# Will this change to a Trainium2 kernel pass its check?

The kernel runs 3 model parts in a row (dino, conformer, roberta) on the 8 cores of one Trainium2 chip. It is written with Tile and Bass and kept as a source tree under src/, which a build step joins into one file. The check builds it, runs it in the instruction-level simulator with the race detector on, and compares the outputs with a reference. The source before the change passes.

## The change

~~~diff
--- a/src/common/columns.py
+++ b/src/common/columns.py
@@ -9,11 +9,13 @@
             self.at[each] = self.total
             self.total += n
         self.pitch = self.total + self.total % 2
-    def load(self, rows, engine, source=lambda name, ap: ap[:].rearrange("(m p) -> m p", p=P)):
+    def copies(self, rows, source=lambda name, ap: ap[:].rearrange("(m p) -> m p", p=P)):
         self.rows = rows
-        for name, n in self.names.items():
-            dst = self.rows[self.at[name] : self.at[name] + n, :]
-            engine.dma_start(out=dst, in_=source(name, self.layer.ins[name]))
+        dst = lambda name: self.rows[self.at[name] : self.at[name] + self.names[name], :]
+        return [(dst(name), source(name, self.layer.ins[name])) for name in self.names]
+    def load(self, rows, engine, **source):
+        for dst, src in self.copies(rows, **source):
+            engine.dma_start(out=dst, in_=src)
     def rows_shape(self):
         return [self.total, self.width]
     def turn(self, bank):
@@ -34,9 +36,8 @@
 class FreeRows:
     def __init__(self, layer, names, rows, pick):
         self.layer, self.names, self.rows, self.pick = layer, names, rows, pick
-    def load(self, engine):
-        for i, name in enumerate(self.names):
-            engine.dma_start(out=self.rows[i : i + 1, :], in_=self.layer.ins[name][:].unsqueeze(0))
+    def copies(self):
+        return [(self.rows[i : i + 1, :], self.layer.ins[name][:].unsqueeze(0)) for i, name in enumerate(self.names)]
     def make_pick(self):
         self.layer.nc.gpsimd.memset(self.pick[:], 0.0)
         diagonal(self.layer.nc, self.pick[:], pattern=[[-1, len(self.names)], [0, P]])
--- a/src/common/stream.py
+++ b/src/common/stream.py
@@ -89,4 +89,9 @@
                 self.tc.add_manual_dep(section, earlier.ins.name, SYNC, reason="leave room for exchanges")
     def burst_to(self, key, **how):
         self.burst(self.left(key), **how)
+    def aside(self, copies, *tiles):
+        ring = self.ring[0].sem
+        with self.tc.tile_critical(done={(ring, 16 * len(copies)): [*tiles]}):
+            for dst, src in copies:
+                self.tc.nc.sync.dma_start(out=dst, in_=src).then_inc(ring, 16)
 
--- a/src/conformer/layer.py
+++ b/src/conformer/layer.py
@@ -10,9 +10,9 @@
 from src.conformer.norm import Turn, finish_moments
 from src.conformer.params import load_small, make_constants, make_halves, more_taps, turn_block, turn_vectors
 from src.conformer.traffic import open_early, share_tokens
-def prefetch(c, engine, after):
+def prefetch(c, after):
     make_constants(c)
-    load_small(c, engine)
+    load_small(c)
     c.burst_to("k", NT // 2 - 1, depth=3, after=after)
 def begin_mlp(c, stage, name, h, part, x, gain, bias):
     c.enter(stage)
--- a/src/conformer/params.py
+++ b/src/conformer/params.py
@@ -13,16 +13,15 @@
     if name == "taps":
         return ap[:, :].rearrange("j (m p) -> (j m) p", p=P)
     return ap[:].rearrange("(m p) -> m p", p=P)
-def load_small(c, engine):
-    c.columns = [Columns(c, names, f"block{i}") for i, names in enumerate(BLOCKS)]
+def load_small(c):
+    c.columns, copies = [Columns(c, names, f"block{i}") for i, names in enumerate(BLOCKS)], []
     for i in (0, 2, 1):
         rows = c.at("vectors").tile(c.columns[i].rows_shape(), BF16, name=f"rows{i}")
-        c.columns[i].load(rows, engine, row_source)
+        copies += c.columns[i].copies(rows, row_source)
         c.columns[i].make(c.at("vectors"))
     c.rot_in = c.at("vectors").tile([P, 2, 64], BF16, name="rot_in")
-    for i, name in enumerate(("cos", "sin")):
-        engine.dma_start(out=c.rot_in[:, i, :], in_=c.ins[name][:, :])
-    c.free.load(engine)
+    copies += [(c.rot_in[:, i, :], c.ins[name][:, :]) for i, name in enumerate(("cos", "sin"))]
+    c.stream.aside(copies + c.free.copies(), *(block.rows for block in c.columns), c.rot_in, c.free.rows)
 def make_constants(c):
     nc, n = c.nc, len(ALONG_FREE)
     c.swap = c.at("const").tile([P, P], BF16, name="swap")
--- a/src/main.py
+++ b/src/main.py
@@ -34,7 +34,7 @@
         dino_stages.mlp(dino, got_all)
         dino_stages.down(dino)
         program.const.more()
-        conformer_stages.prefetch(conformer, program.nc.scalar, after=dino.last_hidden)
+        conformer_stages.prefetch(conformer, after=dino.last_hidden)
         with tc.manual_schedule():
             conformer_stages.mlp_1(conformer, dino.rows[:, 0:1024], beside=lambda: dino_stages.finish(dino))
             conformer_stages.attention(conformer)
--- a/src/roberta/params.py
+++ b/src/roberta/params.py
@@ -18,14 +18,14 @@
         return self.k.arena.region(region).tile(shape, BF16, name=name, at=first + at)
     def load(self, eng):
         ins, whole = self.k.ins, lambda name, ap: ap[:, :]
-        self.qkv.load(self._slab(1, self.qkv.rows_shape(), "qkv_rows"), eng, whole)
+        self.qkv.load(self._slab(1, self.qkv.rows_shape(), "qkv_rows"), eng, source=whole)
         self.raw = BroadcastRows(self.k, self._slab(0, [P, 4, D], "raw"))
         self.raw.load(0, 3, ins["b_o"][0:1, :])
-        self.norms.load(self._slab(1, self.norms.rows_shape(), "norm_rows", 1024), eng, whole)
+        self.norms.load(self._slab(1, self.norms.rows_shape(), "norm_rows", 1024), eng, source=whole)
         for p, name in ((0, "b_a"), (32, "b_m"), (64, "g_a"), (96, "g_m")):
             self.raw.load(p, 0, ins[name][:, :])
         in_chunks = lambda name, ap: ap[:, :].rearrange("l (c m) -> (l c) m", m=P)
-        self.up.load(self._slab(1, self.up.rows_shape(), "up_rows", 3072), eng, in_chunks)
+        self.up.load(self._slab(1, self.up.rows_shape(), "up_rows", 3072), eng, source=in_chunks)
     def add_raw_rows(self):
         self.raw.load(0, 0, self.k.ins["b_down"][:, :], ALU.add)
         self.raw.load(32, 0, self.k.ins["b_o"][1:NL, :], ALU.add)
~~~

## Review

Nothing has been read yet beyond the change itself, which moves small parameter loads from the scalar engine into a critical section on nc.sync that counts a ring semaphore. The question for this look: how does src/common/stream.py set up its ring, its semaphores and its bursts?

~~~text
$ cat -n src/common/stream.py | sed -n '1,80p'
1	from collections import deque
2	from dataclasses import dataclass
3	from math import prod
4	from src.common.names import BF16, P
5	from src.common.sync import SYNC, Count, Waits, follow
6	@dataclass
7	class Load:
8	    key: tuple
9	    place: tuple
10	    shape: list
11	    pieces: list
12	    uses: int = 0
13	    tile: object = None
14	    issued: int = 0
15	def k_tiles(src, per, first=0, n=None):
16	    src = src.rearrange("(k p) n -> p k n", p=P)
17	    n = src.shape[1] if n is None else n
18	    return [(lambda t, k=k: t[:, k : k + per], src[:, first + k : first + k + per]) for k in range(0, n, per)]
19	class Stream:
20	    SEMS = 5
21	    def __init__(self, program):
22	        self.tc, self.arena = program.tc, program.arena
23	        self.queue, self.loads, self.holds = deque(), {}, {}
24	        self.sent, self.held = [], None
25	        self.ring = [Count(program, f"stream{i}") for i in range(self.SEMS)]
26	    def feed(self, loads):
27	        for load in loads:
28	            assert load.key not in self.loads, load.key
29	            self.loads[load.key] = load
30	            self.queue.extend((load, i) for i in range(len(load.pieces)))
31	    def left(self, key):
32	        return max((i for i, (load, _) in enumerate(self.queue) if load.key == key), default=-1) + 1
33	    def amount(self, quarters):
34	        n = 0
35	        while quarters > 0:
36	            load, _ = self.queue[n]
37	            quarters -= prod(load.shape) * 2 // len(load.pieces) >> 18
38	            n += 1
39	        return n
40	    def use(self, key, piece=None):
41	        load = self.loads[key]
42	        assert load.issued > (len(load.pieces) - 1 if piece is None else piece), f"{key} is used before its issue"
43	        if load.uses:
44	            load.uses -= 1
45	        return load.tile
46	    def tile(self, key):
47	        return self.loads[key].tile
48	    def _next(self):
49	        load, i = self.queue.popleft()
50	        if i == 0:
51	            old = self.holds.get(load.place)
52	            assert old is None or not old.uses, f"{load.key} comes before {old.key} has been used up"
53	            self.holds[load.place] = load
54	            region, at = load.place
55	            name = "_".join(str(part) for part in load.key)
56	            load.tile = self.arena.region(region).tile(load.shape, BF16, name=name, at=at)
57	        load.issued = i + 1
58	        part, src = load.pieces[i]
59	        return dict(out=part(load.tile), in_=src() if callable(src) else src)
60	    def hold(self, inst):
61	        self.held = inst
62	    def go(self, n, depth=None, after=None, reason="leave room for instructions and exchanges"):
63	        for i in range(n):
64	            dma = self.tc.nc.sync.dma_start(**self._next())
65	            room = depth(i) if callable(depth) else depth
66	            if room and len(self.sent) >= room:
67	                follow(self.tc, dma, self.sent[-room], reason)
68	            for first in (after, self.held):
69	                if first is not None and (room is None or i < room or first is self.held):
70	                    follow(self.tc, dma, first, reason)
71	            self.sent.append(dma)
72	    def go_to(self, key, **how):
73	        self.go(self.left(key), **how)
74	    def burst(self, n, depth, after=None):
75	        pieces = [(self.queue[0][0], self._next()) for _ in range(n)]
76	        ends = [(self.ring[i % self.SEMS], 16 * (i // self.SEMS + 1)) for i in range(n)]
77	        last = {(load.key, sem): count for (load, _), (sem, count) in zip(pieces, ends)}
78	        done = {(sem.sem, count): [self.tile(key)] for (key, sem), count in last.items()}
79	        with self.tc.tile_critical(done=done) as section:
80	            waits = Waits(self.tc.nc.sync)
~~~

Lines 25 and 76 show a ring of five Count objects and burst thresholds starting at 16 for each burst; lines 1 to 80 did not show the increments or a reset. The question for this look: what do the last lines of burst do with the counts, and does anything clear them?

~~~text
$ cat -n src/common/stream.py | sed -n '79,95p'
79	        with self.tc.tile_critical(done=done) as section:
80	            waits = Waits(self.tc.nc.sync)
81	            for i, (_, how) in enumerate(pieces):
82	                room = depth(i) if callable(depth) else depth
83	                for earlier in (i - room, i - self.SEMS):
84	                    if earlier >= 0:
85	                        waits.reach(*ends[earlier])
86	                self.tc.nc.sync.dma_start(**how).then_inc(ends[i][0].sem, 16)
87	        for earlier in (after, self.held):
88	            if earlier is not None:
89	                self.tc.add_manual_dep(section, earlier.ins.name, SYNC, reason="leave room for exchanges")
90	    def burst_to(self, key, **how):
91	        self.burst(self.left(key), **how)
~~~

In burst, lines 76 to 91 raise ring semaphores by 16 per copy with no clear inside it. The question for this look: which lines of src/ use bursts, rings, critical sections and semaphores, and does any clear a count?

~~~text
$ grep -rnE 'burst|\.ring|tile_critical|semaphore|sem_clear|clear|SEMS|manual_schedule|Stream\(' src
src/main.py:38:        with tc.manual_schedule():
src/main.py:44:        with tc.manual_schedule():
src/dino/layer.py:29:    with k.tc.manual_schedule(engines={ENG.PE, ENG.Activation, ENG.DVE, ENG.SP}):
src/dino/layer.py:44:    with k.tc.manual_schedule(engines={ENG.PE}):
src/dino/project.py:59:    k.stream.burst(n, depth=lambda i: 2 if i < 7 else 3 if i < 21 else 5, after=k.chunk_stored)
src/dino/project.py:131:    with k.tc.manual_schedule():
src/dino/attention.py:103:    with k.tc.tile_critical(name="attention", done=done):
src/common/sync.py:12:        self.sem, self.n = program.semaphore(name), 0
src/common/sync.py:48:        with self.program.tc.tile_critical(name=name, done=self.done):
src/common/stream.py:20:    SEMS = 5
src/common/stream.py:25:        self.ring = [Count(program, f"stream{i}") for i in range(self.SEMS)]
src/common/stream.py:74:    def burst(self, n, depth, after=None):
src/common/stream.py:76:        ends = [(self.ring[i % self.SEMS], 16 * (i // self.SEMS + 1)) for i in range(n)]
src/common/stream.py:79:        with self.tc.tile_critical(done=done) as section:
src/common/stream.py:83:                for earlier in (i - room, i - self.SEMS):
src/common/stream.py:90:    def burst_to(self, key, **how):
src/common/stream.py:91:        self.burst(self.left(key), **how)
src/common/exchange.py:10:        assert len(set(sems)) == len(sems), "two semaphores of one name"
src/common/exchange.py:26:        self.blocks, self.ring = [*blocks], ring_length(blocks)
src/common/exchange.py:32:        n = len(block.sems) if self.cc else self.ring
src/common/program.py:18:        self.stream = Stream(self)
src/common/program.py:22:    def semaphore(self, name):
src/common/program.py:24:            self.sems[name] = self.tc.alloc_semaphore(name)
src/common/program.py:57:    def burst_to(self, *key, **how):
src/common/program.py:58:        self.stream.burst_to((self.name, *key), **how)
src/roberta/layer.py:59:    k.burst_to("w_o", 0, 0, depth=2, after=after)
src/roberta/start.py:12:    k.burst(10)
src/roberta/plan.py:54:    def burst(self, quarters, **how):
src/roberta/steps.py:30:            "w": lambda: k.burst(n, after=k.last_pe),
src/conformer/layer.py:16:    c.burst_to("k", NT // 2 - 1, depth=3, after=after)
~~~

The diff passes dino.last_hidden and drops program.nc.scalar in src/main.py, whose surrounding order has not been seen. The question for this look: what stands before and after the conformer prefetch in program order?

~~~text
$ cat -n src/main.py | sed -n '1,70p'
1	import contextlib
2	from src.common.arena import Row
3	from src.common.program import Layer, Program
4	from src.conformer import config as conformer_config, layer as conformer_stages, plan as conformer_plan
5	from src.dino import config as dino_config, layer as dino_stages, plan as dino_plan
6	from src.roberta import config as roberta_config, layer as roberta_stages, plan as roberta_plan
7	STAGES = (*dino_plan.STAGES, *conformer_plan.STAGES, *roberta_plan.STAGES)
8	PLAN = (
9	    Row("shared", 0, 2560, STAGES[0], STAGES[-1]),
10	    *dino_plan.REGIONS, *dino_plan.BANKS,
11	    *conformer_plan.REGIONS, *conformer_plan.BANKS,
12	    *roberta_plan.REGIONS, *roberta_plan.BANKS,
13	)
14	BLOCKS = (
15	    dino_plan.FIRST_BLOCK, dino_plan.SECOND_BLOCK, conformer_plan.EARLY_BLOCK, conformer_plan.LATE_BLOCK, roberta_plan.BLOCK
16	)
17	def input_shard_spec():
18	    specs = {
19	        "dino": dino_config.input_shard_spec(),
20	        "conformer": conformer_config.input_shard_spec(),
21	        "roberta": roberta_config.input_shard_spec(),
22	    }
23	    return {f"{layer}_{name}": axes for layer, spec in specs.items() for name, axes in spec.items()}
24	def tile_stack_dino_conformer_roberta_b_kernel(tc, ins, outs):
25	    with contextlib.ExitStack() as stack:
26	        program = Program(tc, ins, outs, stack, STAGES, PLAN, BLOCKS)
27	        dino = Layer(program, "dino", outs[0])
28	        conformer = conformer_plan.Conformer(program, "conformer", outs[1])
29	        roberta = roberta_plan.Roberta(program, "roberta", outs[2])
30	        dino.feed(dino_plan.loads(dino))
31	        conformer.feed(conformer_plan.loads(conformer))
32	        roberta.feed(roberta_plan.loads(roberta))
33	        got_all = dino_stages.attention(dino)
34	        dino_stages.mlp(dino, got_all)
35	        dino_stages.down(dino)
36	        program.const.more()
37	        conformer_stages.prefetch(conformer, program.nc.scalar, after=dino.last_hidden)
38	        with tc.manual_schedule():
39	            conformer_stages.mlp_1(conformer, dino.rows[:, 0:1024], beside=lambda: dino_stages.finish(dino))
40	            conformer_stages.attention(conformer)
41	            conformer_stages.convolution(conformer)
42	            conformer_stages.mlp_2(conformer, ahead=lambda after: roberta_stages.prefetch(roberta, after))
43	        roberta_stages.begin(roberta, conformer.x_next, conformer.x_there)
44	        with tc.manual_schedule():
45	            roberta_stages.layers(roberta, beside=lambda: conformer_stages.finish(conformer))
46	        roberta_stages.finish(roberta)
47	        program.exchange.close()
~~~

The diff rewrites load_small in src/conformer/params.py so that copies are gathered first and issued last, after the block columns are made. The question for this look: what do the tiles, the BLOCKS table, and the readers turn_block and turn_vectors look like there?

~~~text
$ cat -n src/conformer/params.py | sed -n '1,80p'
1	from src.common.columns import Columns, FreeRows
2	from src.common.constants import diagonal
3	from src.common.elementwise import scale
4	from src.common.names import ALU, BF16, F32, P
5	from src.conformer.config import D, NT, Q_SCALE, QT, TAPS
6	BLOCKS = (
7	    (("g_f1", 8), ("b_f1", 8)),
8	    (("b_q", 8), ("b_k", 8), ("g_a", 8), ("b_a", 8), ("g_c", 8), ("b_c", 8), ("b_pw1", 16), ("g_dw", 8), ("b_dw", 8)),
9	    (("b_f1up", QT), ("g_f2", 8), ("b_f2", 8), ("b_f2up", QT), ("taps", TAPS * NT)),
10	)
11	ALONG_FREE = ("b_f1down", "b_v", "b_o", "b_pw2", "b_f2down", "g_out", "b_out")
12	def row_source(name, ap):
13	    if name == "taps":
14	        return ap[:, :].rearrange("j (m p) -> (j m) p", p=P)
15	    return ap[:].rearrange("(m p) -> m p", p=P)
16	def load_small(c, engine):
17	    c.columns = [Columns(c, names, f"block{i}") for i, names in enumerate(BLOCKS)]
18	    for i in (0, 2, 1):
19	        rows = c.at("vectors").tile(c.columns[i].rows_shape(), BF16, name=f"rows{i}")
20	        c.columns[i].load(rows, engine, row_source)
21	        c.columns[i].make(c.at("vectors"))
22	    c.rot_in = c.at("vectors").tile([P, 2, 64], BF16, name="rot_in")
23	    for i, name in enumerate(("cos", "sin")):
24	        engine.dma_start(out=c.rot_in[:, i, :], in_=c.ins[name][:, :])
25	    c.free.load(engine)
26	def make_constants(c):
27	    nc, n = c.nc, len(ALONG_FREE)
28	    c.swap = c.at("const").tile([P, P], BF16, name="swap")
29	    nc.gpsimd.memset(c.swap[:], 0.0)
30	    for base in (-64, 64):
31	        diagonal(nc, c.swap[:], base)
32	    rows, pick = c.at("vectors").tile([n, D], BF16, name="free_rows"), c.at("pick").tile([n, n, P], BF16, name="pick")
33	    c.free = FreeRows(c, ALONG_FREE, rows, pick)
34	    c.free.make_pick()
35	def turn_block(c, i):
36	    c.columns[i].turn_and_store(c.psum1(f"rowsT{i}", BF16))
37	def make_halves(c):
38	    n = len(ALONG_FREE)
39	    c.pick_half = c.at("half").tile([n, n, P], BF16, name="pick_half")
40	    scale(c.nc, c.pick_half[:], c.free.pick[:], 0.5)
41	def scaled(c, cols, factor, name):
42	    out = c.at("const").tile([P, cols.shape[1]], F32, name=name)
43	    scale(c.nc, out[:], cols, factor)
44	    return out
45	def turn_rotary(c):
46	    nc, pool = c.nc, c.at("const")
47	    twice = pool.tile([P, 2, 2, 64], BF16, name="rot_twice")
48	    nc.vector.tensor_copy(twice[:], c.rot_in[:].unsqueeze(2).broadcast_to([P, 2, 2, 64]))
49	    c.cosT, c.sinT = pool.tile([P, P], BF16, name="cosT"), pool.tile([P, P], BF16, name="sinT")
50	    turned = c.psum1("rotT", BF16)
51	    for i in range(2):
52	        nc.tensor.transpose(turned[:, i * P : (i + 1) * P], twice[:, i, :, :].rearrange("p a b -> p (a b)"), c.const.ident[:])
53	    nc.vector.tensor_copy(c.cosT[:], turned[:, 0:P])
54	    scale(nc, c.sinT[0:64, :], turned[0:64, P : 2 * P], -1.0)
55	    nc.vector.tensor_copy(c.sinT[64:P, :], turned[64:P, P : 2 * P])
56	def turn_vectors(c):
57	    turn_block(c, 1)
58	    turn_rotary(c)
59	    c.neg_bq = scaled(c, c.vec("b_q", 0, NT), -Q_SCALE, "neg_bq")
60	    c.half_gate_bias = scaled(c, c.vec("b_pw1", NT, NT), 0.5, "half_gate_bias")
61	def more_taps(c, n):
62	    for i in range(c.taps_made, min(c.taps_made + n, TAPS * NT)):
63	        c.nc.vector.tensor_scalar(c.diag[:, i, :], c.const.ident[:], c.vec("taps", i), 0.5, ALU.mult, ALU.mult)
64	    c.taps_made = min(c.taps_made + n, TAPS * NT)
~~~

Line 76 of src/common/stream.py counts the thresholds from zero on every burst; no line of src/ with clear appeared, and docs/ has not been searched. The question for this look: which docs pages describe tile_critical and its done thresholds?

~~~text
$ grep -rnE 'tile_critical|done=' docs
(library or docs, not printed)
~~~

The diff changes the signature of Columns.load and replaces FreeRows.load with FreeRows.copies in src/common/columns.py. The question for this look: which lines of src/ call load, prefetch or load_small, and would any positional call break?

~~~text
$ grep -rnE '\.load\(|Columns\(|FreeRows\(|prefetch\(|load_small|turn_block\(|turn_vectors\(|last_hidden|\.stream\b' src
src/main.py:37:        conformer_stages.prefetch(conformer, program.nc.scalar, after=dino.last_hidden)
src/main.py:42:            conformer_stages.mlp_2(conformer, ahead=lambda after: roberta_stages.prefetch(roberta, after))
src/dino/params.py:28:    k.vec, k.ffn_vec = Columns(k, LATER, "later"), Columns(k, FFN, "ffn")
src/dino/params.py:30:        block.load(k.at("const").tile(block.rows_shape(), BF16, name=f"{block.name}_rows"), k.nc.gpsimd)
src/dino/params.py:33:def turn_vectors(k, bank):
src/dino/project.py:56:def prefetch(k):
src/dino/project.py:59:    k.stream.burst(n, depth=lambda i: 2 if i < 7 else 3 if i < 21 else 5, after=k.chunk_stored)
src/dino/project.py:67:        raw_q, raw_k = (k.stream.tile(("dino", "raw_qk"))[:, i] for i in range(2))
src/dino/project.py:68:        raw_v = k.stream.tile(("dino", "raw_v"))
src/dino/project.py:107:            "lp": lambda: prefetch(k),
src/dino/plan.py:5:from src.common.stream import Load, k_tiles
src/dino/attention.py:96:        sec.side.do(*turn_vectors(k, k.side_ps[:].bitcast(BF16)))
src/dino/attention.py:147:        own_x, woA, woB, ls_row = (k.stream.tile(("dino", n)) for n in ("own_x", "woA", "woB", "ls_row"))
src/dino/ln1.py:13:        k.stream.go(1)
src/dino/gate_up.py:28:            k.last_hidden = shifted_multiply(nc, hid, up[:, at : at + m], k.ffn_vec("b_up", f), act[:, at : at + m])
src/dino/gate_up.py:47:    follow(k.tc, first, k.last_hidden, "DVE is busy with LN2 and the first hidden tiles before")
src/common/program.py:6:from src.common.stream import Stream
src/common/program.py:18:        self.stream = Stream(self)
src/common/program.py:34:        self.ex, self.stream = program.exchange, program.stream
src/common/program.py:50:        self.stream.feed(loads)
src/common/program.py:52:        return self.stream.use((self.name, *key), piece)
src/common/program.py:54:        return self.stream.left((self.name, *key))
src/common/program.py:56:        self.stream.go_to((self.name, *key), **how)
src/common/program.py:58:        self.stream.burst_to((self.name, *key), **how)
src/roberta/params.py:10:        self.qkv = Columns(k, per_layer(("b_q", "b_k", "b_v")), "qkv", [slice(P * c, P * (c + 1)) for c in range(4)], DL)
src/roberta/params.py:12:        self.norms = Columns(k, per_layer(NORMS), "norms", ktiles, D)
src/roberta/params.py:13:        self.up = Columns(k, [("b_up", NL * KF)], "up")
src/roberta/params.py:21:        self.qkv.load(self._slab(1, self.qkv.rows_shape(), "qkv_rows"), eng, whole)
src/roberta/params.py:23:        self.raw.load(0, 3, ins["b_o"][0:1, :])
src/roberta/params.py:24:        self.norms.load(self._slab(1, self.norms.rows_shape(), "norm_rows", 1024), eng, whole)
src/roberta/params.py:26:            self.raw.load(p, 0, ins[name][:, :])
src/roberta/params.py:28:        self.up.load(self._slab(1, self.up.rows_shape(), "up_rows", 3072), eng, in_chunks)
src/roberta/params.py:30:        self.raw.load(0, 0, self.k.ins["b_down"][:, :], ALU.add)
src/roberta/params.py:31:        self.raw.load(32, 0, self.k.ins["b_o"][1:NL, :], ALU.add)
src/roberta/layer.py:56:def prefetch(k, after):
src/roberta/layer.py:58:    k.params.load(k.nc.gpsimd)
src/roberta/layer.py:63:    k.stream.hold(there)
src/roberta/plan.py:5:from src.common.stream import Load, k_tiles
src/roberta/plan.py:55:        self.stream.go(self.stream.amount(quarters), **how)
src/roberta/ffn.py:55:        line.when_filled(last, *(k.stream.tile(("roberta", "w_up", self.layer, s)) for s in range(4)), k.y_T)
(62 lines in all)
~~~

Both Conformer columns and src/roberta/params.py callers fit the new signatures, and src/main.py line 37 has the sole prefetch caller of the conformer; the docs listing pointed to programming-models/02-tile.md lines 118 to 160. The question for this look: what happens to counts shared by two sections, and does a section wait for outstanding increments of an earlier one?

~~~text
$ cat -n docs/trainium-docs/programming-models/02-tile.md | sed -n '114,168p'
(library or docs, not printed)
~~~

Line 24 of src/common/program.py keeps its semaphores by name, and ring[0] is the same object in aside and in every burst. The question for this look: which docs lines state limits or race rules for semaphore values or outstanding DMAs on one semaphore?

~~~text
$ grep -rnE '[Ss]emaphore race|maximum value|max(imum)? semaphore|semaphore.*(overflow|limit|32767|65535|511|255)|two DMAs.*semaphore|same semaphore' docs
(library or docs, not printed)
~~~

src/main.py line 2 imports from src/common/arena.py, and the copies write tiles of regions named vectors whose placement was not shown. The question for this look: how does src/common/arena.py place tiles, and what does region.tile do at each placement and stage?

~~~text
$ cat -n src/common/arena.py | sed -n '1,80p'
1	from dataclasses import dataclass, replace
2	from math import prod
3	from src.common.names import BANK, F32
4	@dataclass(frozen=True)
5	class Row:
6	    region: str
7	    first: int
8	    size: int
9	    since: str
10	    until: str
11	    bufs: int = 1
12	    psum: bool = False
13	def rows(layer, *table):
14	    full = lambda name: name if "." in name else f"{layer}.{name}"
15	    return tuple(Row(full(region), first, size, full(a), full(b), *bufs) for region, first, size, a, b, *bufs in table)
16	def bank_rows(layer, *table):
17	    table = [(region, first * BANK, size * BANK, *rest) for region, first, size, *rest in table]
18	    return tuple(replace(row, psum=True) for row in rows(layer, *table))
19	def bytes_of(shape, dtype):
20	    size = prod(shape[1:]) * (4 if "32" in str(dtype) else 2)
21	    return -(-size // 32) * 32
22	class Region:
23	    def __init__(self, arena, row):
24	        self.arena, self.row = arena, row
25	        self.used, self.slots, self.turns = 0, {}, {}
26	    def tile(self, shape, dtype, name, bufs=None, tag=None, at=None):
27	        self.arena.check_stage(self.row)
28	        size = bytes_of(shape, dtype)
29	        tag, bufs, room = tag or name, bufs or self.row.bufs, max(size, BANK) if self.row.psum else size
30	        if at is not None or tag not in self.slots:
31	            first = self.used if at is None else at
32	            self.slots[tag] = (self.row.first + first, room, bufs)
33	            self.used = max(self.used, first + room * bufs)
34	        offset, room, bufs = self.slots[tag]
35	        assert self.used <= self.row.size, f"{self.row.region}: {self.used} of {self.row.size} bytes used at {name}"
36	        assert size <= room, f"{self.row.region}: {name} is larger than its slot"
37	        if self.row.psum:
38	            turns = {} if bufs == 1 else {"tag": f"{self.row.region}.{tag}", "bufs": bufs}
39	            return self.arena.psum.tile(shape, dtype, name=name, offset=offset, **turns)
40	        n = self.turns[tag] = self.turns.get(tag, -1) + 1
41	        return self.arena.sbuf.tile(shape, dtype, name=name, offset=offset + n % bufs * room)
42	class Arena:
43	    def __init__(self, tc, stack, stages, plan):
44	        self.stages, self.now, self.regions = stages, 0, {}
45	        self.rows = {row.region: row for row in plan}
46	        assert len(self.rows) == len(plan), "two regions of one name"
47	        self.check_plan([row for row in plan if not row.psum], tc.nc.sbuf_bytes_remaining - 32)
48	        self.check_plan([row for row in plan if row.psum], 8 * BANK)
49	        self.sbuf = stack.enter_context(tc.sbuf_pool(name="arena", bufs=1))
50	        self.psum = stack.enter_context(tc.psum_pool(name="banks", bufs=1))
51	    def span(self, row):
52	        return self.stages.index(row.since), self.stages.index(row.until)
53	    def check_plan(self, table, room):
54	        table.sort(key=lambda row: row.first)
55	        for i, row in enumerate(table):
56	            a, b = self.span(row)
57	            assert row.first % 32 == 0 and row.first + row.size <= room, f"{row.region} does not fit"
58	            assert a <= b, row.region
59	            for other in table[i + 1 :]:
60	                a2, b2 = self.span(other)
61	                meet = other.first < row.first + row.size and a2 <= b and a <= b2
62	                assert not meet, f"{row.region} and {other.region} meet at byte {other.first}"
63	    def enter(self, stage):
64	        assert self.stages.index(stage) >= self.now, stage
65	        self.now = self.stages.index(stage)
66	    def check_stage(self, row):
67	        a, b = self.span(row)
68	        assert a <= self.now <= b, f"{row.region} is asked for a tile in {self.stages[self.now]}"
69	    def region(self, name):
70	        if name not in self.regions:
71	            self.regions[name] = Region(self, self.rows[name])
72	        return self.regions[name]
73	class Banks:
74	    def __init__(self, region):
75	        self.region = region
76	        self.free = list(range(8))
77	        self.held = {}
78	    def take(self, shape, dtype=F32, n=1):
79	        starts = [b for b in self.free if n == 1 or (b % 2 == 0 and b + 1 in self.free)]
80	        first = min(starts, key=lambda b: max(self.free.index(b + i) for i in range(n)))
~~~

src/conformer/params.py lines 19 to 32 place the five written tiles in region vectors, whose row is part of the conformer plan. The question for this look: where does this region lie, from which stage to which, and where does the k weight lie?

~~~text
$ cat -n src/conformer/plan.py | sed -n '1,80p'
1	import concourse.bass as bass
2	from src.common.arena import bank_rows, rows
3	from src.common.exchange import Block
4	from src.common.names import CORES, F32, P
5	from src.common.program import Layer
6	from src.common.stream import Load, k_tiles
7	from src.conformer.config import D, HALO_TILES, NT, OUT_GROUPS, QUERY_STEPS
8	TILE = 2 * D
9	WEIGHT = NT * TILE
10	STAGES = ("conformer.mlp1", "conformer.attention", "conformer.conv", "conformer.mlp2")
11	REGIONS = rows(
12	    "conformer",
13	    ("recv", 2560, 8192, "dino.down", "attention"),
14	    ("const", 10752, 3328, "dino.down", "mlp2"),
15	    ("keep", 15968, 6 * TILE, "mlp1", "mlp2"),
16	    ("up", 28256, WEIGHT, "dino.down", "mlp2"),
17	    ("down", 44640, WEIGHT, "dino.down", "mlp2"),
18	    ("vectors", 61024, 4096, "dino.down", "mlp2"),
19	    ("part", 65120, 3 * TILE, "dino.down", "mlp2"),
20	    ("mlp1", 81248, 14336, "mlp1", "mlp1"),
21	    ("attention", 72032, 32256, "attention", "attention"),
22	    ("conv", 72032, 8320, "conv", "conv"),
23	    ("mlp2", 72032, 18432, "mlp2", "mlp2"),
24	    ("h", 106592, 4 * TILE, "dino.down", "mlp2"),
25	    ("k", 114784, WEIGHT, "dino.down", "conv"),
26	    ("q", 131168, WEIGHT, "dino.down", "conv"),
27	    ("v", 147552, WEIGHT, "dino.down", "conv"),
28	    ("work", 163936, 5152, "dino.down", "mlp2", 3),
29	    ("handover.x", 169088, 2 * TILE, "mlp1", "roberta.first"),
30	    ("pick", 173728, 1792, "dino.down", "mlp2"),
31	    ("o", 175936, WEIGHT, "mlp1", "attention"),
32	    ("diag", 192320, 9 * TILE, "mlp1", "conv"),
33	    ("half", 210752, 1792, "mlp1", "mlp2"),
34	)
35	def _mlp(name):
36	    parts = [f"{name}_p{j}{half}" for j in (1, 2, 3) for half in range(2)]
37	    return [*(f"{name}_h{j}" for j in (1, 2, 3)), f"{name}_h_sent", *parts, f"{name}_p_sent"]
38	EARLY_BLOCK = Block(
39	    *_mlp("f1"), *(f"q{i}" for i in range(len(QUERY_STEPS))), "q_sent", "k", "v",
40	    *(f"mix{s}" for s in range(1, CORES)), "mix_sent",
41	)
42	LATE_BLOCK = Block(
43	    *_mlp("f2"), *(f"halo{g}" for g in range(len(HALO_TILES))), "halo_sent", *(f"next{i}" for i in range(len(OUT_GROUPS))),
44	    "out", "out_sent",
45	)
46	BANKS = bank_rows("conformer", ("one", 0, 4, "mlp1", "mlp2", 4), ("two", 4, 4, "mlp1", "mlp2", 2))
47	class Conformer(Layer):
48	    def psum1(self, name, dtype=F32):
49	        return self.at("one").tile([P, 512 if dtype == F32 else 1024], dtype, name=name, tag="one")
50	    def psum2(self, name):
51	        return self.at("two").tile([P, 1024], F32, name=name, tag="two")
52	    def w(self, name, k, cols):
53	        return self.weight(name, k // 2)[:, k % 2, cols]
54	    def vec(self, name, i=0, n=1):
55	        return next(block for block in self.columns if name in block.names)(name, i, n)
56	def up_of(w, key):
57	    for k in range(NT):
58	        yield Load((key, k), ("conformer.up", k * TILE), [P, D], [(lambda t: t[:], w[k * P : (k + 1) * P, :])])
59	def loads(c):
60	    w = {name: ap[:, :] for name, ap in c.ins.items() if name.startswith("w_")}
61	    def heads(i):
62	        def piece(s):
63	            def src():
64	                head = (c.program.index("sync").rank + s) % CORES
65	                return w["w_o"][bass.ds(head * P, P), :]
66	            return lambda t: t[:, s % 4, :], src
67	        return Load(("o", i), ("conformer.o", i * WEIGHT // 2), [P, 4, D], [piece(s) for s in range(4 * i, 4 * i + 4)])
68	    def square(name, key, region):
69	        for i in range(NT // 2):
70	            place = (f"conformer.{region}", 2 * i * TILE)
71	            yield Load((key, i), place, [P, 2, D], k_tiles(w[name], 2, 2 * i, 2))
72	    yield from up_of(w["w_f1up"], "f1up")
73	    yield from square("w_f1down", "f1down", "down")
74	    yield from square("w_k", "k", "k")
75	    yield from square("w_q", "q", "q")
76	    yield heads(0)
77	    yield from square("w_v", "v", "v")
78	    yield heads(1)
79	    for i, region in enumerate(("conformer.q", "conformer.k")):
80	        yield Load(("pw1", i), (region, 0), [P, 4, 2 * D], k_tiles(w["w_pw1"], 1, 4 * i, 4))
~~~

Line 157 of the Tile page makes an increment on a listed semaphore wait for the full count of the section before; arena.py line 41 places every SBUF tile in one pool, and conformer.vectors is bytes 61024 to 65120. The question for this look: which Dino regions cover those bytes, and until which stage?

~~~text
$ cat -n src/dino/plan.py | sed -n '1,80p'
1	import concourse.bass as bass
2	from src.common.arena import bank_rows, rows
3	from src.common.exchange import Block
4	from src.common.names import BANK, CORES, F32, P
5	from src.common.stream import Load, k_tiles
6	from src.dino.config import D, DH, DR, E, FC, FH, G, HD, KT, NC, NDR, NFC, OUT_CHUNKS, TAIL, TG
7	SLOT = KT * FC * 2
8	STAGES = ("dino.ln1", "dino.project", "dino.attention", "dino.oproj", "dino.gate_up", "dino.down")
9	REGIONS = rows(
10	    "dino",
11	    ("x2", 2560, 11520, "ln1", "gate_up"),
12	    ("const", 14080, 1888, "ln1", "down"),
13	    ("early0", 15968, SLOT, "ln1", "down"),
14	    ("early1", 28256, SLOT, "ln1", "gate_up"),
15	    ("early2", 40544, 2 * SLOT, "project", "gate_up"),
16	    ("rows_in", 40544, 7296, "ln1", "ln1"),
17	    ("att", 65120, 65888, "ln1", "attention"),
18	    ("own", 131008, 9216, "project", "attention"),
19	    ("in", 140224, 23424, "ln1", "project"),
20	    ("chunk", 163648, 6464, "ln1", "project", 2),
21	    ("exps", 140224, 33952, "attention", "attention"),
22	    ("wo", 175936, 3 * SLOT, "ln1", "oproj"),
23	    ("h2", 65120, 6912, "oproj", "gate_up"),
24	    ("handover.rows", 72032, 3072, "oproj", "conformer.mlp1"),
25	    ("tail", 75104, 6144, "oproj", "conformer.mlp1"),
26	    ("hidden", 81248, 25344, "oproj", "down"),
27	    ("late", 114784, 4 * SLOT, "oproj", "gate_up"),
28	    ("ln2", 163936, 5472, "oproj", "gate_up"),
29	    ("gate", 169408, 3456, "oproj", "gate_up", 3),
30	    ("final", 172864, 864, "down", "down", 3),
31	    ("right", 175936, 3 * SLOT, "gate_up", "down"),
32	)
33	CHUNKS_OUT = range(len(OUT_CHUNKS))
34	FIRST_BLOCK = Block(*(f"h{c}" for c in range(NC)), "mixA", "mixB")
35	SECOND_BLOCK = Block(
36	    *(f"h2{g}" for g in range(G)), *(f"hid{c}" for c in range(NFC)), "x2", *(f"hand{c}" for c in CHUNKS_OUT),
37	    *(f"y{c}" for c in CHUNKS_OUT), "y_sent",
38	)
39	BANKS = bank_rows(
40	    "dino",
41	    ("turned", 0, 2, "ln1", "project"),
42	    ("q01", 2, 2, "ln1", "project", 2),
43	    ("k01", 4, 2, "ln1", "project", 2),
44	    ("qk2", 6, 2, "ln1", "project", 2),
45	    ("scores", 0, 4, "attention", "attention"),
46	    ("acc", 4, 3, "attention", "attention"),
47	    ("side", 7, 1, "attention", "attention"),
48	    ("any", 0, 8, "oproj", "gate_up"),
49	    ("sums", 0, 5, "down", "down", 5),
50	    ("row_turns", 5, 2, "down", "down", 2),
51	)
52	EARLY = (("dino.early0", 0), ("dino.early1", 0), ("dino.early2", 0), ("dino.early2", SLOT))
53	GATE_UP = (*EARLY, *(("dino.late", i * SLOT) for i in range(4)))
54	DOWN = (*(("dino.right", i * SLOT) for i in range(3)), ("dino.early0", 0))
55	PIECES = 4
56	def qk_bank(k, name):
57	    return k.at(name).tile([P, 512], F32, name=name)
58	def any_bank(k, i):
59	    return k.at("any").tile([P, 512], F32, name=f"b{i}", at=i * BANK)
60	def loads(k):
61	    ins, rank = k.ins, lambda: k.program.index("sync").rank
62	    raw = {name: ins[name][:, :].rearrange("(p j) n -> p j n", p=P) for name in ("w_q", "w_k", "w_v")}
63	    raw_qk = [(lambda t, i=i: t[:, i], raw[name]) for i, name in enumerate(("w_q", "w_k"))]
64	    yield Load(("raw_qk",), ("dino.early0", 0), [P, 2, KT, HD], raw_qk)
65	    yield Load(("raw_v",), ("dino.early1", 0), [P, KT, HD], [(lambda t: t[:], raw["w_v"])])
66	    rest = P - TG
67	    own_x = [
68	        (lambda t: t[:, 0, :], lambda: ins["x"][bass.ds(rank() * P, TG), :]),
69	        (lambda t: t[0:rest, 1, :], lambda: ins["x"][bass.ds(rank() * P + TG, rest), :]),
70	        (lambda t: t[rest:TG, 1, :], lambda: ins["x"][bass.ds(rank() * TAIL + CORES * P, TAIL), :]),
71	    ]
72	    yield Load(("own_x",), ("dino.own", 0), [TG, G, D], own_x)
73	    yield Load(("ls_row",), ("dino.own", 6144), [P, D], [(lambda t: t[:], ins["ls_a"][:].partition_broadcast(P))])
74	    heads = ins["w_o"][:, :].rearrange("(r s) n -> s r n", s=HD)
75	    pair = ins["w_o"][:, :].rearrange("(m two s) n -> two s m n", s=HD, two=2)
76	    wo_a = [(lambda t, r=r: t[:, r, :], heads[0:P, r, :]) for r in range(CORES)]
77	    yield Load(("woA",), ("dino.wo", 0), [P, CORES, D], wo_a)
78	    wo_b = [
79	        (lambda t, i=i, m=m: t[i * E : (i + 1) * E, m : m + 2, :], pair[i, P:HD, m : m + 2, :]) for i in range(2) for m in (0, 2)
80	    ]
~~~

Dino early2 starts at 40544 with 2 slots of 12288 (28256 minus 15968), so it ends at 65120 over the vectors bytes, until gate_up. DMA page (engines/05-dma-engines.md) line 152 condemns a threshold below the sum of the copies in flight, and aside lists its tiles at the whole sum of its copies. The simulator's own limits stayed unread. The question for the check: does the full threshold, with the ring shared with the bursts, order every reader?

## Verdict

1. The Conformer's small loads leave ordinary scalar-engine DMAs for one nc.sync section: 25 copies (2 + 5 + 9 block rows, 2 rotary, 7 free rows) on ring[0], with threshold 16 * 25 = 400.
2. All five written tiles are now listed at 400, and Tile page lines 149 to 153 give readers that wait. Line 152 of the DMA page makes partial counts unsafe with several copies in flight, but 400 is the whole sum.
3. Weightiest risk: the burst for k, next on ring[0], could fill the count early (stream.py lines 76 to 86). Tile page line 157 rebases its waits and holds its increment back until the section before has added its full count. The same rule covers Dino's earlier burst (project.py line 59).
4. Bytes: vectors at 61024 overlaps Dino early2, which ends at 40544 + 2 * 12288 = 65120 and lives until gate_up. Arena line 41 makes both pool tiles, so the body waits for the old users.
5. Queue: the body has no wait of its own between its copies. A deadlock stays open, unlikely.
6. Signatures: the Dino and Roberta callers fit. A detector objection to 25 copies on one semaphore stays open, unlikely. Passes is likely.

Forecast: passes.

## The check

~~~text
tile_stack_dino_conformer_roberta_b.py: 49 modules, 3336 lines
Relative error of output 0 in the simulator: 2.994e-03
Relative error of output 1 in the simulator: 4.722e-03
Relative error of output 2 in the simulator: 7.187e-03
1 passed
~~~

## What the pass rests on

The check passed, so a wait for the sum of 400 with 25 copies in flight is accepted. The candidate for removal is the value at which the tiles are listed: a first partial count for the tiles, while the full count stays listed. The question for this look: which lib lines say what a wait below that sum proves?

~~~text
$ grep -rnE 'wait|value|new_val|unordered|proof|strict' lib/concourse/race_detector.pyi
(library or docs, not printed)
~~~

The dependency of the first reader on the section needs its listed value, and the burst for k waits in the same ring. The question for this look: which lines of src/common/turn.py name the engine that reads the block rows, and in which order?

~~~text
$ grep -rnE 'def turn_into|transpose|nc\.' src/common/turn.py
3:def turn_into(nc, slots, srcs, ident):
6:        last = nc.tensor.transpose(slot, src, ident[0:n, 0:n])
9:    return (nc.scalar.copy if on_act else nc.vector.tensor_copy)(out, src)
12:        return nc.scalar.activation(out, src, func, bias=shift, scale=1.0 if gain is None else gain)
14:        return nc.vector.tensor_scalar(out, src, shift, None, ALU.add)
15:    return nc.vector.tensor_scalar(out, src, gain, shift, ALU.mult, ALU.add)
~~~

turn_block(c, 0) in src/conformer/layer.py line 29 comes after open_early(c) on line 28, whose body was not read. The question for this look: does open_early touch the tensor engine or nc.sync work before the first transpose?

~~~text
$ grep -rnE 'def |nc\.|\.ex\.|wait|weight\(' src/conformer/traffic.py
5:def mlp_buffers(c, name):
9:def open_early(c):
14:    c.ex.open(EARLY_BLOCK, *recv, *c.h1[1:], *c.part1.values())
15:def open_late(c):
22:    c.ex.open(LATE_BLOCK, *c.halo_recv, c.x_next, *c.y.landings, *c.h2[1:], *c.part2.values())
23:def slot(j):
25:def send_queries(c, src):
32:    c.ex.post(*sends)
34:        c.ex.arrives(f"q{i}", *(c.q_recv[:, slot(j), :] for j in steps))
35:def send_mix(c, j, src):
37:    c.ex.post(Send(lambda me: (me + j) % CORES, c.mix_recv[:, s, :], src, f"mix{s}", "mix_sent", None))
38:    c.ex.arrives(f"mix{s}", c.mix_recv[:, s, :])
39:def send_halo(c, group, src):
48:    c.ex.post(*sends)
49:    c.ex.arrives(f"halo{group}", recv[:])
50:def share_tokens(c, name, h):
52:    c.ex.post(*(Send(away(j), h[j][:], h[0][:], f"{name}_h{j}", f"{name}_h_sent") for j in (1, 2, 3)))
53:    return [c.ex.arrives(f"{name}_h{j}", h[j][:]) for j in (1, 2, 3)][-1]
54:def send_parts(c, name, order, recv, parts):
58:            c.ex.post(Send(lambda r: r ^ j, dst, parts[j][half][:], sem, f"{name}_p_sent"))
59:            c.ex.arrives(sem, dst)
~~~

The stub listing pointed to race_detector.pyi line 179 for a semaphore change from an old to a new value, turn.py line 6 puts the first reader, a transpose, on the tensor engine, and traffic.py line 14 shows open_early opening an exchange. The question for this look: does the stub in its lines 98 to 177 say when a partial count is a semaphore race?

~~~text
$ cat -n lib/concourse/race_detector.pyi | sed -n '98,177p'
(library or docs, not printed)
~~~

The question for this look: what do lines 176 to 255 add on semaphore changes and on completion proofs of copies in flight?

~~~text
$ cat -n lib/concourse/race_detector.pyi | sed -n '176,255p'
(library or docs, not printed)
~~~

The stub lines gave no rule for a partial count, so the race class stays unsettled. The patch keeps the full sum listed for the ring and hands the tiles a first value of 16. The question for this run: does the check report a race on the small rows?

The value at which aside lists its tiles, the sum of 16 per copy over 25 copies, is what makes each reader wait until all of them have landed. Here the sum stays listed, with no tiles, so later sections still count all 25 copies. The tiles are listed at 16, a value that several copies in flight can reach. The transposes of the block rows in turn_block then follow no proof that the copies have landed, and the race detector likely raises a race on these rows.

~~~diff
--- a/src/common/stream.py
+++ b/src/common/stream.py
@@ -91,7 +91,7 @@
         self.burst(self.left(key), **how)
     def aside(self, copies, *tiles):
         ring = self.ring[0].sem
-        with self.tc.tile_critical(done={(ring, 16 * len(copies)): [*tiles]}):
+        with self.tc.tile_critical(done={(ring, 16 * len(copies)): [], (ring, 16): [*tiles]}):
             for dst, src in copies:
                 self.tc.nc.sync.dma_start(out=dst, in_=src).then_inc(ring, 16)
 
~~~

The build likely succeeds and the run stops with the race detector's RaceCondition, likely a data race between a copy of the block rows on nc.sync and the first tensor-engine transpose in turn_block, rather than a SemaphoreRace.

~~~text
tile_stack_dino_conformer_roberta_b.py: 49 modules, 3336 lines
E   concourse.bass_interp.WorkerRaceCondition: Worker process crashed during simulation: 5 (exit code 1), 6 (exit code 1)
E   Worker 5 raised bass_rust.SemaphoreRace: PE (I-29000) waits for semaphore $101 stream0 >= 112, which can be met by SP (I-9982) (incremented it to 112) and also by SP (I-9982) (incremented it to 112), SP (I-9983) (incremented it to 128), SP (I-9984) (incremented it to 144), SP (I-9985) (incremented it to 160), SP (I-9986) (incremented it to 176), SP (I-9987) (incremented it to 192), SP (I-9988) (incremented it to 208), SP (I-9989) (incremented it to 224), SP (I-9990) (incremented it to 240), SP (I-9991) (incremented it to 256), SP (I-9992) (incremented it to 272), SP (I-9993) (incremented it to 288), SP (I-9994) (incremented it to 304), SP (I-9995) (incremented it to 320), SP (I-9996) (incremented it to 336), SP (I-9997) (incremented it to 352), SP (I-9998) (incremented it to 368), SP (I-9999) (incremented it to 384), SP (I-10000) (incremented it to 400), SP (I-10001) (incremented it to 416), SP (I-10002) (incremented it to 432), SP (I-10003) (incremented it to 448), SP (I-10004) (incremented it to 464), SP (I-10005) (incremented it to 480), SP (I-10006) (incremented it to 496), S
E   (The other workers' errors are in this exception's `raised`, and on stderr.)
1 failed
~~~

## Why

In src/common/stream.py, aside starts 25 copies on nc.sync with no wait of its own between them, each adding 16 to stream0. The passing version lists the block rows, rot_in and the free rows at 16 * len(copies), the whole sum. The broken version kept that sum listed without tiles and listed the tiles at 16. It failed with a SemaphoreRace: a PE wait for stream0 >= 112 could be met by SP I-9982 and also by later SP increments, printed up to 496. The runs do not isolate the order against the bursts on stream0 or against Dino's early2 bytes.

The broken version's forecast slipped in expecting a data race: the detector reported the semaphore wait.

In these runs, with several copies adding to one semaphore and no wait between them, tiles listed at their sum held and tiles listed at 16 failed.

Read before the verdict: src/common/stream.py:1-80, src/common/stream.py:79-95, src/main.py:1-70, src/conformer/params.py:1-80, docs/trainium-docs/programming-models/02-tile.md:114-168, src/common/arena.py:1-80, src/conformer/plan.py:1-80, src/dino/plan.py:1-80.
